# Will this change to a Trainium2 kernel pass its check?

The kernel runs 3 model parts in a row (gte, moonl, ernie) on the 8 cores of one Trainium2 chip. It is written with Tile and Bass and kept as a source tree under src/, which a build step joins into one file. The check builds it, runs it in the instruction-level simulator with the race detector on, and compares the outputs with a reference. The source before the change passes.

## The change

~~~diff
--- a/src/moonl/first.py
+++ b/src/moonl/first.py
@@ -63,38 +63,40 @@
     pe.wait_ge(s.fh, 1)
     pe.wait_ge(s.xf1, 3 * GOT)
     half(k, m.mwg, 4)
+def pe_up(k):
+    half(k, k.m.mwu, 5)
 def pe(k):
     pe, m, s = k.nc.tensor, k.m, k.s
-    half(k, m.mwu, 5)
-    side.pe_squares(k)
     pe.wait_ge(s.fa, 2)
     out = k.bank.f32(6, 8 * COLS).rearrange("p (m c) -> p m c", m=8)
     for f in range(len(HIDDEN)):
         for i in range(8):
             last = pe.matmul(out[:, i], m.mwd[:, f, i * 128 : i * 128 + 128], m.fhid[:, f, :], start=f == 0 and i == 0, stop=f == len(HIDDEN) - 1 and i == 7)
-        k.fill(1)
     last.then_inc(s.fd, 1)
-    k.fill(26)
+    side.pe_mean(k)
+    side.pe_squares(k)
+    k.fill(32)
     side.pe_rows(k)
 def act(k):
     act, m, s = k.nc.scalar, k.m, k.s
     act.preload_act_table(CFG.FUNC)
-    side.act_squares(k)
     act.wait_ge(s.fg, 1)
     act.activation(m.fact[:], k.bank.f32(4, len(HIDDEN) * COLS), CFG.FUNC).then_inc(s.fa, 1)
     act.preload_act_table_set(TABLES)
-    side.act_rstd(k)
-def dve(k):
+def dve_hidden(k):
     dve, m, s = k.nc.vector, k.m, k.s
     dve.wait_ge(s.fg, 2)
     dve.wait_ge(s.fa, 1)
     dve.tensor_tensor(m.fhid[:].rearrange("p f c -> p (f c)"), m.fact[:], k.bank.f32(5, len(HIDDEN) * COLS), op=ALU.mult).then_inc(s.fa, 1)
+def dve(k):
+    dve, m, s = k.nc.vector, k.m, k.s
     dve.wait_ge(s.fd, 1)
     dve.tensor_copy(m.fpart[:].rearrange("p b (m n) -> p b m n", m=8), down(k)).then_inc(s.fp, 1)
     for j, x in enumerate((0, 1)):
         b = SLOT.index(x)
         dve.tensor_tensor(columns(m.fu[:, j]), columns(residual(k)[:, b]), down(k)[:, b], op=ALU.add).then_inc(s.fs, 1)
     flat = lambda ap: ap.rearrange("p j n -> p (j n)")
+    side.dve_center(k)
     side.dve_out(k)
     for x in range(1, 4):
         dve.wait_ge(s.fs, x + 1)
--- a/src/moonl/oproj.py
+++ b/src/moonl/oproj.py
@@ -1,4 +1,4 @@
-from src.common import exchange, warm
+from src.common import exchange
 from src.common.consts import col
 from src.common.exchange import GOT
 from src.common.isa import ALU, cast
@@ -23,21 +23,21 @@
     for r in range(8):
         last = pe.transpose(k.bank.bf(6, 512)[:, 64 * r : 64 * r + 64], m.mixR[:, r, :], k.c.id[:64, :64])
     last.then_inc(s.mtd, 1)
-    warm.keep(k, 2, 1)
+    first.pe_gate(k)
     pe.wait_ge(s.mtd, 4)
     for j in range(8):
         for r in range(8):
             last = pe.matmul(out(k)[:, j, :], m.mwo[:, r, j * 128 : j * 128 + 128], m.mixT[:, r, :], start=r == 0, stop=r == 7)
     last.then_inc(s.op, 1)
-    first.pe_gate(k)
+    first.pe_up(k)
     rms_pe(k, 2, 2, m.sq2[:], k.bank.f32(1, 64), range(8))
-    side.pe_mean(k)
 def act(k):
     m, s = k.m, k.s
     first.act_norm(k)
     keys.act(k, keys.LATE)
     k.nc.scalar.wait_ge(s.mtd, 3)
     k.nc.scalar.copy(m.mixT[:].rearrange("p r n -> p (r n)"), k.bank.bf(6, 512)).then_inc(s.mtd, 1)
+    first.act(k)
     k.nc.scalar.wait_ge(s.rx, 2)
     rms_act(k, 2, 2, m.x2[:], m.sq2[:], m.rs2[:], k.bank.f32(1, 64), 8, k.c.eps[:, 1:2])
 def dve(k):
@@ -52,8 +52,8 @@
         dve.tensor_tensor(m.x2[:, a : b + 1], out(k)[:, a : b + 1], x(k, a, b), op=ALU.add).then_inc(s.rx, 1)
     dve.wait_ge(s.rx, 2)
     dve.tensor_tensor(m.xg2[:], m.x2[:], cast(col(k, "moonl_g_m"), 64), op=ALU.mult).then_inc(s.ng, 1)
+    first.dve_hidden(k)
     rms_dve(k, 2, 2, m.xg2[:], m.rs2[:], m.h2[:, 0])
-    side.dve_center(k)
 def pool(k):
     first.pool_send(k)
     k.nc.gpsimd.wait_ge(k.s.no, H2)
--- a/src/schedule.py
+++ b/src/schedule.py
@@ -39,9 +39,9 @@
     items += [gate(s.s_x1, 3 * SENT)] + out_w + gate_up[:3]
     items += [gate(s.s_part, 3 * SENT), gate(s.gt, 4)] + gate_up[3:] + keys[:3]
     items += [gate(s.s_lat, 4 * SENT), gate(s.up, 4)] + keys[3:] + [gate(s.mz, 1)] + down_w + e_loads.key_value_w(k)
-    items += [gate(s.vp, 4)] + values[:3] + [gate(s.s_mmix, SENT)] + e_keys.gates(gate, s, 8) + queries[:2]
-    items += [gate(s.s_h2, 3 * SENT)] + e_keys.gates(gate, s, len(e_keys.GROUPS)) + queries[2:]
-    last = [gate(s.s_f2, 4 * SENT)] + values[3:] + e_loads.out_w(k)
+    items += [gate(s.vp, 4)] + values[:3] + [gate(s.s_mmix, SENT), gate(s.fh, 1)] + e_keys.gates(gate, s, 8) + queries[:2]
+    items += e_keys.gates(gate, s, len(e_keys.GROUPS)) + queries[2:]
+    last = [gate(s.s_h2, 3 * SENT), gate(s.s_f2, 4 * SENT)] + values[3:] + e_loads.out_w(k)
     return items, last + e_loads.gate_w(k) + e_loads.up_w(k) + e_loads.down_w(k)
 def sp(k):
     nc, s = k.nc, k.s
@@ -140,7 +140,8 @@
     m_ahead.act_exp(k)
     attention.act(k, k.ma)
     m_oproj.act(k)
-    m_first.act(k)
+    g_side.act_squares(k)
+    g_side.act_rstd(k)
     e_qkv.act(k)
     m_mlp.act_up(k, (0,))
     e_attn.act(k)
~~~

## Review

The diff moves the gate and up products of src/moonl/first.py and the gte side work against src/moonl/oproj.py. This look, taken from the first hunk, asks which banks, semaphores and tiles pe_gate and pe use in src/moonl/first.py, and what surrounds them.

~~~text
$ cat -n src/moonl/first.py | sed -n '1,80p'
1	from src.common import exchange
2	from src.common.consts import col
3	from src.common.exchange import GOT
4	from src.common.isa import ALU, BF, F32, cast, spread
5	from src.common.norms import TABLES, rms_act, rms_pe
6	from src.common.stream import landed
7	from src.ernie import keys
8	from src.gte import side
9	from src.moonl.config import CFG, FIRST, HIDDEN
10	from src.moonl.inp import x
11	SLOT = (1, 0, 2, 3)
12	OWN = SLOT.index(0)
13	N = 8 * FIRST
14	COLS = len(SLOT) * FIRST
15	def normed(k):
16	    return k.m.hF[:, :, 0 : N // 2].bitcast(BF).rearrange("p b (t n) -> p b t n", t=8)
17	def residual(k):
18	    return k.m.hF[:, :, N // 2 : N // 2 + N]
19	def down(k):
20	    return k.bank.f32(6, 8 * COLS).rearrange("p (m b n) -> p b m n", m=8, b=len(SLOT))
21	def columns(ap):
22	    return ap.rearrange("p (t n) -> p t n", t=8)
23	def own(k):
24	    return columns(residual(k)[:, OWN])
25	def dve_residual(k, out):
26	    dve = k.nc.vector
27	    dve.wait_ge(k.s.fw, 5)
28	    for a, b in ((0, 6), (6, 8)):
29	        dve.tensor_tensor(own(k)[:, a:b], out[:, a:b, 0:FIRST], x(k, a, b - 1)[:, :, 0:FIRST], op=ALU.add).then_inc(k.s.fx, 1)
30	def act_norm(k):
31	    act, m, s = k.nc.scalar, k.m, k.s
32	    act.wait_ge(s.fx, 2)
33	    rms_act(k, 2, 1, own(k), columns(m.fsq[:]), m.frs[:], k.bank.f32(3, FIRST, at=480), 8, k.c.eps[:, 1:2])
34	def pe_squares(k):
35	    rms_pe(k, 2, 1, columns(k.m.fsq[:]), k.bank.f32(3, FIRST, at=480), range(8))
36	def dve_norm(k):
37	    dve, m, s = k.nc.vector, k.m, k.s
38	    dve.wait_ge(s.fx, 2)
39	    dve.tensor_tensor(columns(m.fxg[:]), own(k), cast(col(k, "moonl_g_m"), FIRST), op=ALU.mult).then_inc(s.ng, 1)
40	    dve.wait_ge(s.ng, 4)
41	    dve.wait_ge(s.nr, 4)
42	    dve.tensor_tensor(normed(k)[:, OWN], columns(m.fxg[:]), spread(m.frs[:], 1, 8), op=ALU.mult).then_inc(s.fh, 1)
43	def pool_send(k):
44	    m, s = k.m, k.s
45	    k.nc.gpsimd.wait_ge(s.fh, 1)
46	    exchange.to_die(k, [(x, m.hF[:, SLOT.index(x)], m.hF[:, OWN], s.xf1) for x in range(1, 4)], s.sent)
47	def pool_clear(k):
48	    k.nc.gpsimd.wait_ge(k.s.op, 1)
49	    k.nc.gpsimd.memset(k.m.mwd[:, 5], 0.0).then_inc(k.s.mz, 1)
50	    k.nc.gpsimd.memset(k.m.land1[:].bitcast(F32), 0.0).then_inc(k.s.mz, 1)
51	def half(k, w, b):
52	    out = k.bank.f32(b, len(HIDDEN) * COLS).rearrange("p (f b n) -> p f b n", f=len(HIDDEN), b=len(SLOT))
53	    for f, first in enumerate(HIDDEN):
54	        for t in range(8):
55	            last = k.nc.tensor.matmul(out[:, f], w[:, t, first : first + 128], normed(k)[:, :, t, :], start=t == 0, stop=t == 7)
56	    last.then_inc(k.s.fg, 1)
57	def pe_gate(k):
58	    pe, m, s = k.nc.tensor, k.m, k.s
59	    for name in ("mwg", "mwu", "mwd"):
60	        landed(k, pe, name)
61	    pe.wait_ge(s.kev_a, len(keys.ON_ACT))
62	    pe.wait_ge(s.kev_d, len(keys.ON_DVE))
63	    pe.wait_ge(s.fh, 1)
64	    pe.wait_ge(s.xf1, 3 * GOT)
65	    half(k, m.mwg, 4)
66	def pe(k):
67	    pe, m, s = k.nc.tensor, k.m, k.s
68	    half(k, m.mwu, 5)
69	    side.pe_squares(k)
70	    pe.wait_ge(s.fa, 2)
71	    out = k.bank.f32(6, 8 * COLS).rearrange("p (m c) -> p m c", m=8)
72	    for f in range(len(HIDDEN)):
73	        for i in range(8):
74	            last = pe.matmul(out[:, i], m.mwd[:, f, i * 128 : i * 128 + 128], m.fhid[:, f, :], start=f == 0 and i == 0, stop=f == len(HIDDEN) - 1 and i == 7)
75	        k.fill(1)
76	    last.then_inc(s.fd, 1)
77	    k.fill(26)
78	    side.pe_rows(k)
79	def act(k):
80	    act, m, s = k.nc.scalar, k.m, k.s
~~~

Bank use is shown: half writes bank 4 or 5, down bank 6, norm squares bank 3. Lines 59-60 make pe_gate wait for mwg, mwu and mwd, while pool_clear at 47-50 waits s.op before incrementing s.mz. An unchanged line in the diff of src/schedule.py has gate(s.mz, 1) ahead of down_w. Where do down_w, its gate and pool_clear stand in src/schedule.py?

~~~text
$ cat -n src/schedule.py | sed -n '20,99p'
20	from src.gte import turn as g_turn
21	from src.moonl import ahead as m_ahead
22	from src.moonl import attn as m_attn
23	from src.moonl import first as m_first
24	from src.moonl import inp as m_inp
25	from src.moonl import lift as m_lift
26	from src.moonl import loads as m_loads
27	from src.moonl import mlp as m_mlp
28	from src.moonl import oproj as m_oproj
29	from src.moonl import plan as m_plan
30	from src.moonl import proj as m_proj
31	from src.moonl import reorder as m_reorder
32	from src.moonl import rows as m_rows
33	def loads(k):
34	    s, gate = k.s, stream.gate
35	    out_w, gate_up, down_w, keys, queries, values = m_loads.out_w(k), m_loads.gate_up_w(k), m_loads.down_w(k), e_loads.keys(k), e_loads.queries(k), e_loads.values(k)
36	    m_queries = m_loads.queries(k)
37	    items = g_loads.own(k) + m_queries[:6]
38	    items += [gate(s.s_mix, 2 * SENT)] + m_queries[6:] + m_loads.latent(k)
39	    items += [gate(s.s_x1, 3 * SENT)] + out_w + gate_up[:3]
40	    items += [gate(s.s_part, 3 * SENT), gate(s.gt, 4)] + gate_up[3:] + keys[:3]
41	    items += [gate(s.s_lat, 4 * SENT), gate(s.up, 4)] + keys[3:] + [gate(s.mz, 1)] + down_w + e_loads.key_value_w(k)
42	    items += [gate(s.vp, 4)] + values[:3] + [gate(s.s_mmix, SENT)] + e_keys.gates(gate, s, 8) + queries[:2]
43	    items += [gate(s.s_h2, 3 * SENT)] + e_keys.gates(gate, s, len(e_keys.GROUPS)) + queries[2:]
44	    last = [gate(s.s_f2, 4 * SENT)] + values[3:] + e_loads.out_w(k)
45	    return items, last + e_loads.gate_w(k) + e_loads.up_w(k) + e_loads.down_w(k)
46	def sp(k):
47	    nc, s = k.nc, k.s
48	    first = g_loads.inputs(k) + g_loads.out_w(k) + g_loads.gate_w(k) + g_loads.up_w(k) + g_loads.down_w(k)
49	    sizes = []
50	    stream.issue(k, first, sizes, bound=None)
51	    k.pid = nc.sync.partition_id()
52	    rest, last = loads(k)
53	    k.at = stream.places(first + rest + last)
54	    stream.issue(k, rest, sizes)
55	    stream.issue(k, last, sizes, stream.CALM)
56	    nc.sync.wait_ge(s.rw, 3)
57	    nc.sync.wait_ge(s.l0, 2 * FIRST_GOT)
58	    nc.sync.nop().then_inc(s.done0, 1)
59	def pool(k):
60	    nc, s = k.nc, k.s
61	    consts.pool(k)
62	    g_qkv.pool_fill(k)
63	    g_turn.pool(k)
64	    g_qkv.pool(k, k.g.wkh, k.g.wk, "wk")
65	    g_qkv.pool(k, k.g.wqh, k.g.wq, "wq")
66	    exchange.hello(k)
67	    consts.pool_loads(k)
68	    attention.pool(k, k.ga)
69	    g_attn.pool(k)
70	    g_oproj.pool(k)
71	    m_reorder.pool(k)
72	    m_first.pool_clear(k)
73	    g_mlp.pool(k)
74	    m_inp.pool(k)
75	    m_proj.pool(k)
76	    m_lift.pool(k)
77	    g_rows.pool(k)
78	    g_side.pool_parts(k)
79	    attention.pool(k, k.ma)
80	    e_mlp.clear(k)
81	    g_side.pool_sum(k)
82	    m_attn.pool(k)
83	    m_oproj.pool(k)
84	    m_first.pool(k)
85	    e_oproj.pool(k)
86	    m_mlp.pool(k, (0, 1, 2))
87	    m_rows.pool(k)
88	    e_mlp.pool(k)
89	    m_rows.pool_done(k)
90	    for sem, sends in ((s.s_mpart, 3), (s.s_f2, 4), (s.sent, 18)):
91	        nc.gpsimd.wait_ge(sem, sends * SENT)
92	def pe(k):
93	    k.pid_pe = k.nc.tensor.partition_id()
94	    k.nc.tensor.wait_ge(k.s.ones, 1)
95	    warm.keep(k, 6, 7)
96	    g_turn.pe(k, (0, 1, 2))
97	    g_turn.pe_biases(k)
98	    g_turn.pe_tables(k)
99	    g_qkv.pe(k, 0)
~~~

pool_clear at line 72 stands before m_proj.pool and attention.pool(k, k.ma), so its s.op wait is likely met by an earlier gte increment; line 41 gates down_w on s.mz early. This look, from the last hunk of the diff in src/schedule.py, asks in which order PE, ACT and DVE call the moonl, gte and ernie parts.

~~~text
$ cat -n src/schedule.py | sed -n '99,178p'
99	    g_qkv.pe(k, 0)
100	    g_turn.pe(k, (3, 4))
101	    g_qkv.pe(k, 1)
102	    g_qkv.pe(k, 2)
103	    g_qkv.pe_values(k)
104	    g_attn.pe(k, k.ga)
105	    g_turn.pe_own(k)
106	    params.pe(k)
107	    g_oproj.pe(k)
108	    g_mlp.pe(k)
109	    m_inp.pe(k)
110	    m_proj.pe(k)
111	    g_rows.pe(k)
112	    g_side.pe_down(k)
113	    e_keys.pe(k, e_keys.EARLY)
114	    m_lift.pe(k)
115	    m_attn.pe(k, k.ma)
116	    m_oproj.pe(k)
117	    k.fill.give(m_mlp.steps(k))
118	    m_first.pe(k)
119	    e_qkv.pe(k)
120	    e_attn.pe(k)
121	    e_oproj.pe(k)
122	    e_mlp.pe(k)
123	    m_rows.pe(k)
124	    e_mlp.pe_down(k)
125	    e_mlp.finish_pe(k)
126	def act(k):
127	    consts.act_loads(k)
128	    k.nc.scalar.preload_act_table_set("natural_log_exp_and_others")
129	    g_turn.act(k)
130	    g_qkv.act(k)
131	    attention.act(k, k.ga)
132	    g_turn.act_own(k)
133	    g_oproj.act(k)
134	    g_mlp.act(k)
135	    m_inp.act(k)
136	    m_proj.act(k)
137	    g_side.act_parts(k)
138	    e_keys.act(k, e_keys.EARLY)
139	    m_lift.act(k)
140	    m_ahead.act_exp(k)
141	    attention.act(k, k.ma)
142	    m_oproj.act(k)
143	    m_first.act(k)
144	    e_qkv.act(k)
145	    m_mlp.act_up(k, (0,))
146	    e_attn.act(k)
147	    m_mlp.act_up(k, (1, 2))
148	    e_oproj.act(k)
149	    m_mlp.act_parts(k, (0, 1, 2))
150	    e_mlp.act(k)
151	    m_rows.act(k)
152	    e_mlp.act_part(k)
153	    e_mlp.finish_act(k)
154	def dve(k):
155	    k.pid_dve = k.nc.vector.partition_id()
156	    g_turn.dve(k)
157	    g_qkv.dve(k)
158	    attention.dve(k, k.ga)
159	    params.dve(k)
160	    g_oproj.dve(k)
161	    g_mlp.dve(k)
162	    m_inp.dve(k)
163	    g_side.dve_hidden(k)
164	    m_proj.dve(k)
165	    g_rows.dve(k)
166	    e_keys.dve(k, e_keys.EARLY)
167	    m_lift.dve(k)
168	    m_ahead.dve_max(k)
169	    attention.dve(k, k.ma)
170	    m_oproj.dve(k)
171	    m_first.dve(k)
172	    e_qkv.dve(k)
173	    g_side.dve_rows(k)
174	    m_mlp.dve_up(k, (0,))
175	    e_qkv.dve_turn(k)
176	    e_attn.dve(k)
177	    e_attn.dve_mix(k)
178	    m_mlp.dve_up(k, (1, 2))
~~~

The orders of PE and ACT are now shown, and that of DVE as far as line 178. This look follows the calls side.pe_mean, side.pe_squares, side.pe_rows, side.dve_center, side.act_squares and side.act_rstd in the diff, imported from src.gte at line 8 of src/moonl/first.py. Which tiles and banks do they use, side.pe_rows apart?

~~~text
$ cat -n src/gte/side.py | sed -n '1,80p'
1	from src.common import exchange, norms
2	from src.common.consts import col
3	from src.common.exchange import GOT
4	from src.common.isa import ALU
5	from src.gte.config import CFG, HIDDEN, SIDE
6	COLS = 4 * SIDE
7	RUN, PART, SUMS = 5, 4, 3
8	def hidden(k, bank):
9	    return k.bank.f32(bank, len(HIDDEN) * COLS)
10	def down(k):
11	    return k.bank.f32(0, 6 * COLS).rearrange("p (m x n) -> p x m n", m=6, x=4)
12	def first_half(k, w, bank, sem):
13	    out = hidden(k, bank).rearrange("p (f x n) -> p f x n", f=len(HIDDEN), x=4)
14	    for f, first in enumerate(HIDDEN):
15	        for t in range(6):
16	            last = k.nc.tensor.matmul(out[:, f], w[:, t, first : first + 128], k.g.x1S[:, :, t, :], start=t == 0, stop=t == 5)
17	    last.then_inc(sem, 1)
18	def pe_gate(k):
19	    k.nc.tensor.wait_ge(k.s.no, norms.X1S)
20	    k.nc.tensor.wait_ge(k.s.xs1, 3 * GOT)
21	    first_half(k, k.g.wg, 2, k.s.gt)
22	def pe_up(k):
23	    first_half(k, k.g.wu, 3, k.s.up)
24	def act_gate(k):
25	    k.nc.scalar.wait_ge(k.s.gt, len(CFG.GROUPS) + 1)
26	    k.nc.scalar.activation(k.g.actS[:], hidden(k, 2), CFG.FUNC).then_inc(k.s.ga, 1)
27	def dve_hidden(k):
28	    dve, g, s = k.nc.vector, k.g, k.s
29	    dve.wait_ge(s.up, len(CFG.GROUPS) + 1)
30	    dve.wait_ge(s.ga, len(CFG.GROUPS) + 1)
31	    dve.tensor_tensor(g.hidS[:].rearrange("p f n -> p (f n)"), g.actS[:], hidden(k, 3), op=ALU.mult).then_inc(s.hd, 1)
32	def pe_down(k):
33	    pe, g, s = k.nc.tensor, k.g, k.s
34	    pe.wait_ge(s.hd, len(CFG.GROUPS) + 1)
35	    out = k.bank.f32(0, 6 * COLS).rearrange("p (m c) -> p m c", m=6)
36	    for m in range(6):
37	        for f in range(6):
38	            last = pe.matmul(out[:, m], g.wd[:, f, m * 128 : m * 128 + 128], g.hidS[:, f, :], start=f == 0, stop=f == 5)
39	    last.then_inc(s.dn, 1)
40	def act_parts(k):
41	    act, g, s = k.nc.scalar, k.g, k.s
42	    act.wait_ge(s.dn, RUN)
43	    act.copy(g.partS[:].rearrange("p x (m n) -> p x m n", m=6), down(k)[:, 1:4])
44	    act.copy(g.ownS[:], down(k)[:, 0]).then_inc(s.pt, 1)
45	def pool_parts(k):
46	    g, s = k.g, k.s
47	    k.nc.gpsimd.wait_ge(s.pt, PART)
48	    exchange.to_die(k, [(x, g.psumS[:, x - 1], g.partS[:, x - 1], s.xps) for x in range(1, 4)], s.sent)
49	def received(k):
50	    return k.g.psumS[:].rearrange("p x (t n) -> p x t n", t=6)
51	def pool_sum(k):
52	    pool, g, s = k.nc.gpsimd, k.g, k.s
53	    pool.wait_ge(s.no, norms.X1F)
54	    pool.wait_ge(s.xps, 3 * GOT)
55	    for j, more in enumerate((g.ownS[:], received(k)[:, 0], received(k)[:, 1])):
56	        if j:
57	            pool.wait_ge(s.su, SUMS + j)
58	        pool.tensor_tensor(g.x1F[:], g.x1F[:], more, op=ALU.add).then_inc(s.su, 1)
59	def dve_total(k):
60	    k.nc.vector.wait_ge(k.s.su, SUMS + 3)
61	    norms.ln_dve_sum(k, k.g.x1F[:], received(k)[:, 2], k.g.zbS[:], k.g.zS[:])
62	def sums(k):
63	    return k.bank.f32(6, SIDE, at=256), k.bank.f32(1, SIDE, at=256)
64	def pe_mean(k):
65	    norms.ln_pe_mean(k, [(k.s.zb, 3, k.g.zbS[:])], sums(k)[0])
66	def dve_center(k):
67	    norms.ln_dve_center(k, 2, 3, k.g.zS[:], k.g.cS[:], sums(k)[0])
68	def act_squares(k):
69	    norms.ln_act_squares(k, 2, k.g.cS[:], k.g.sqS[:])
70	def pool_gain(k):
71	    norms.ln_pool(k, 2, 3, k.g.cS[:], k.g.xgS[:], col(k, "gte_g_m"))
72	def pe_squares(k):
73	    norms.ln_pe_squares(k, 2, 3, k.g.sqS[:], sums(k)[1])
74	def act_rstd(k):
75	    norms.ln_act_rstd(k, 2, 3, 768, k.g.rsS[:], sums(k)[1], k.c.eps[:, 0:1])
76	def dve_out(k):
77	    norms.ln_dve_out(k, 2, 3, k.g.cS[:], k.g.xgS[:], k.g.rsS[:], col(k, "gte_b_m"), ((k.g.y0S[:], slice(0, SIDE)),))
78	def turned(k):
79	    return k.bank.bf(6, 768, rows=(0, SIDE))
80	def pe_rows(k):
~~~

side.py line 63 puts the mean in bank 6 at 256 and the squares in bank 1 at 256, while first.py line 20 spreads down over bank 6 with 8 * COLS columns. How large are FIRST, SIDE and HIDDEN, and who else writes or reads banks 1, 4, 5 and 6?

~~~text
$ grep -rnE '^(FIRST|SIDE|HIDDEN|COLS)\b|, FIRST, |bank\.(f32|bf)\((1|4|5|6|k|b)\b|def (f32|bf)\(' src
src/gte/side.py:6:COLS = 4 * SIDE
src/gte/side.py:63:    return k.bank.f32(6, SIDE, at=256), k.bank.f32(1, SIDE, at=256)
src/gte/side.py:79:    return k.bank.bf(6, 768, rows=(0, SIDE))
src/gte/turn.py:15:    return k.bank.bf(6 + j, 640)
src/gte/turn.py:31:        last = pe.transpose(k.bank.bf(4, 2, at=2 * part), k.c.b_rows[:, 128 * part : 128 * part + 128], k.c.id[:2, :2])
src/gte/turn.py:45:        last = pe.transpose(k.bank.bf(1, 480)[:, 80 * t : 80 * t + 80], g.xo[:, t * 128 : t * 128 + 128], k.c.id[:80, :80])
src/gte/turn.py:67:    nc.vector.tensor_copy(c.qkb[:], k.bank.bf(4, 4)).then_inc(s.par, 1)
src/gte/turn.py:77:    k.nc.scalar.copy(k.g.xoT[:].rearrange("p t n -> p (t n)"), k.bank.bf(1, 480)).then_inc(k.s.own, 1)
src/gte/config.py:6:HIDDEN = [128 * f for f in range(6)]
src/gte/attn.py:18:        return k.bank.f32(4 + (5 * h + i) % 2, 320)
src/gte/attn.py:33:        return k.bank.f32(6 + h % 2, 195).rearrange("p (x d) -> p x d", d=65)
src/gte/plan.py:23:SIDE = {
src/ernie/config.py:2:COLS = SEQ * GROUP
src/ernie/mlp.py:28:    act.activation(e.eact[:], k.bank.f32(4, 72), ACT.Silu).then_inc(s.eh, 1)
src/ernie/mlp.py:37:    dve.tensor_tensor(e.ehid[:].rearrange("p f n -> p (f n)"), e.eact[:], k.bank.f32(5, 72), op=ALU.mult).then_inc(s.eh, 1)
src/ernie/mlp.py:60:        last = pe.matmul(k.bank.f32(6, 192), k.c.id[:], e.parts[:, r, :], start=r == 0, stop=r == 7)
src/ernie/mlp.py:65:            last = pe.transpose(k.bank.bf(4 + half, 512, rows=(0, 24))[:, t * 128 : t * 128 + 128], e.yT[:, 4 * half + t, :], k.c.id[:])
src/ernie/mlp.py:72:    dve.tensor_tensor(out, k.bank.f32(6, 192).rearrange("p (t i r) -> p t i r", t=8, r=8), e.x2A[:].rearrange("p r (t i) -> p t i r", t=8), op=ALU.add).then_inc(s.ey, 1)
src/ernie/mlp.py:74:    dve.tensor_copy(e.erows[:, 0:512], k.bank.bf(4, 512, rows=(0, 24))).then_inc(s.done2, 1)
src/ernie/mlp.py:78:    act.copy(e.erows[:, 512:1024], k.bank.bf(5, 512, rows=(0, 24))).then_inc(s.done2, 1)
src/ernie/attn.py:7:    return k.bank.f32(b, COLS * n).rearrange("p (t c) -> p t c", c=COLS)
src/ernie/attn.py:11:    new = k.bank.f32(5, COLS)
src/ernie/attn.py:23:    pe.transpose(k.bank.f32(4, 128, rows=(0, COLS)), e.m1[:], k.c.id_f[:]).then_inc(s.ep, 1)
src/ernie/attn.py:32:        last = pe.matmul(k.bank.f32(4, COLS), k.c.ones[:], e.pT[:, t, :], start=t == 0, stop=t == NK - 1)
src/ernie/attn.py:38:            last = pe.matmul(k.bank.f32(6, COLS)[:, 8 * j : 8 * j + 8], e.vc[:, j, t, :], e.pT[:, t, 8 * j : 8 * j + 8], start=t == 0, stop=t == NK - 1)
src/ernie/attn.py:47:    act.activation(e.pn[:], k.bank.f32(5, COLS), ACT.Exp, scale=SCALE).then_inc(s.ew, 1)
src/ernie/attn.py:54:    dve.tensor_tensor(e.m1[:], e.m1[:], k.bank.f32(5, COLS), op=ALU.max).then_inc(s.em, 1)
src/ernie/attn.py:58:    dve.tensor_reduce(e.m3[:], k.bank.f32(4, 128, rows=(0, COLS)), axis=AX.X, op=ALU.max).then_inc(s.em, 1)
src/ernie/attn.py:67:    dve.tensor_tensor(e.tot[:], k.bank.f32(4, COLS), e.pn[:], op=ALU.add).then_inc(s.en, 1)
src/ernie/attn.py:71:    dve.tensor_tensor(e.pvn[:], k.bank.f32(6, COLS), e.pvn[:], op=ALU.add).then_inc(s.en, 1)
src/ernie/qkv.py:22:    ps = k.bank.f32(4, 60).rearrange("p (j s n) -> p j s n", j=10, s=2)
src/ernie/qkv.py:31:    pe.matmul(k.bank.f32(5, 54), k.c.swap_f[:], e.qk[:, 0:9].rearrange("p j n -> p (j n)"), start=True, stop=True).then_inc(s.ep, 1)
src/ernie/qkv.py:43:    dve.tensor_copy(e.qk[:].rearrange("p j n -> p (j n)"), k.bank.f32(4, 60)).then_inc(s.er, 1)
src/ernie/qkv.py:48:    dve.scalar_tensor_tensor(e.eq6[:].rearrange("p j n -> p (j n)"), k.bank.f32(5, 54), k.c.ecs[:, 1:2], e.et[:].rearrange("p j n -> p (j n)"), op0=ALU.mult, op1=ALU.add).then_inc(s.er, 1)
src/ernie/oproj.py:21:        last = pe.matmul(k.bank.f32(5, 3), k.c.ones[:], e.esq2[:, t, :], start=t == 0, stop=t == 7)
src/ernie/oproj.py:26:        last = pe.transpose(k.bank.bf(4, 1024, rows=(0, 3))[:, t * 128 : t * 128 + 128], e.eh2[:, t, :], k.c.id[:])
src/ernie/oproj.py:31:        last = pe.transpose(k.bank.bf(6, 192)[:, 24 * t : 24 * t + 24], e.h2R[:, t * 128 : t * 128 + 128], k.c.id[:24, :24])
src/ernie/oproj.py:38:    act_rstd(k, k.bank.f32(5, 3), 1024, k.c.eps[:, 1:2], 7, e.ers2[:])
src/ernie/oproj.py:56:    dve.tensor_copy(e.hrow[:], k.bank.bf(4, 1024, rows=(0, 3))).then_inc(s.er3, 1)
src/ernie/oproj.py:60:    dve.tensor_copy(e.h2A[:].rearrange("p t n -> p (t n)"), k.bank.bf(6, 192)).then_inc(s.er3, 1)
(71 lines in all)
~~~

The list of 71 lines was cut at 40 and showed gte HIDDEN as six parts but no value of FIRST or SIDE, nor the moonl banks. Sums in bank 6 at 256 are safe beside down only if 8 * 4 * FIRST stays at or below 256. Where are FIRST, SIDE and moonl HIDDEN set?

~~~text
$ grep -rnE '\b(FIRST|SIDE)\b.*=|= .*\b(FIRST|SIDE) |HIDDEN = |^(FIRST|SIDE|PLACES)|def (bank|f32|bf|keep|give|fill|__call__)\b|import .*(FIRST|SIDE)' src
src/gte/side.py:5:from src.gte.config import CFG, HIDDEN, SIDE
src/gte/side.py:63:    return k.bank.f32(6, SIDE, at=256), k.bank.f32(1, SIDE, at=256)
src/gte/config.py:5:MAIN, SIDE = 64, 16
src/gte/config.py:6:HIDDEN = [128 * f for f in range(6)]
src/gte/plan.py:23:SIDE = {
src/gte/oproj.py:5:from src.gte.config import MAIN, SIDE
src/ernie/mlp.py:2:from src.common.exchange import FIRST_GOT
src/ernie/attn.py:5:def bank(k, part):
src/ernie/keys.py:12:def bank(k, g):
src/moonl/first.py:9:from src.moonl.config import CFG, FIRST, HIDDEN
src/moonl/first.py:29:        dve.tensor_tensor(own(k)[:, a:b], out[:, a:b, 0:FIRST], x(k, a, b - 1)[:, :, 0:FIRST], op=ALU.add).then_inc(k.s.fx, 1)
src/moonl/first.py:33:    rms_act(k, 2, 1, own(k), columns(m.fsq[:]), m.frs[:], k.bank.f32(3, FIRST, at=480), 8, k.c.eps[:, 1:2])
src/moonl/first.py:35:    rms_pe(k, 2, 1, columns(k.m.fsq[:]), k.bank.f32(3, FIRST, at=480), range(8))
src/moonl/first.py:39:    dve.tensor_tensor(columns(m.fxg[:]), own(k), cast(col(k, "moonl_g_m"), FIRST), op=ALU.mult).then_inc(s.ng, 1)
src/moonl/config.py:4:HIDDEN = [128 * f for f in range(5)] + [576]
src/moonl/config.py:6:FIRST = 3
src/moonl/rows.py:2:from src.common.exchange import FIRST_GOT
src/moonl/plan.py:24:FIRST = stack(BEYOND, BEYOND + 768 + 1536, ("hF", (P, 4, 36), F32), ("frecv", (P, 3, 2, 24), BF), ("fact", (P, 72), F32), ("fhid", (P, 6, 12), BF), ("fpart", (P, 4, 24), BF), ("fu", (P, 2, 24), F32))
src/moonl/plan.py:25:FIRST_END = FIRST["fu"][0] + 192
src/moonl/plan.py:26:FIRST_NORM = stack(FIRST["fact"][0], FIRST["fhid"][0], ("fsq", (P, 24), BF), ("fxg", (P, 24), F32), ("frs", (P, 3), F32))
src/moonl/lift.py:3:from src.moonl.config import FIRST
src/moonl/lift.py:38:    dve.tensor_copy(m.mqF[:].rearrange("p h (r i) -> p h r i", i=FIRST), m.qA[:].rearrange("p r (h n) -> p h r n", h=2)[:, :, :, 0:FIRST])
src/moonl/ahead.py:4:from src.moonl.config import FIRST, SCALE
src/moonl/ahead.py:13:    return k.bank.f32(3, 8 * FIRST, at=400).rearrange("p (t n) -> p t n", t=8)
src/schedule.py:4:from src.common.exchange import FIRST_GOT, SENT
src/common/warm.py:2:def keep(k, n, bank):
src/common/arena.py:25:    def f32(self, bank, cols, rows=(0, P), at=0):
src/common/arena.py:27:    def bf(self, bank, cols, rows=(0, P), at=0):
src/common/mlp.py:3:def bank(k, cfg, b, j):
src/common/fill.py:10:    def give(self, steps):
src/common/fill.py:12:    def __call__(self, n):
src/common/exchange.py:4:FIRST_BITS = {1: 16, 2: 16, 3: 16, 4: 8, 5: 8, 6: 8, 7: 8}
src/common/exchange.py:5:FIRST_GOT = sum(FIRST_BITS.values())
~~~

FIRST is 3 and SIDE is 16. This look follows the diff's hunks in src/moonl/oproj.py, where first.pe_gate, first.act and first.dve_hidden are moved. Which banks do out(k), the transposes and rms_pe use there, and what do PE, ACT and DVE wait for on each side?

~~~text
$ cat -n src/moonl/oproj.py | sed -n '1,70p'
1	from src.common import exchange, warm
2	from src.common.consts import col
3	from src.common.exchange import GOT
4	from src.common.isa import ALU, cast
5	from src.common.norms import H2, rms_act, rms_dve, rms_pe
6	from src.common.stream import landed
7	from src.ernie import keys
8	from src.gte import side
9	from src.moonl import ahead, first
10	from src.moonl.inp import x
11	def out(k):
12	    return k.bank.f32(0, 512).rearrange("p (t n) -> p t n", t=8)
13	def pe(k):
14	    pe, m, s = k.nc.tensor, k.m, k.s
15	    landed(k, pe, "mwo")
16	    pe.wait_ge(s.dg, 16)
17	    pe.wait_ge(s.nm, 5)
18	    ahead.pe_out(k)
19	    keys.pe(k, keys.LATE[0:2])
20	    first.pe_squares(k)
21	    keys.pe(k, keys.LATE[2:])
22	    pe.wait_ge(s.xm, GOT)
23	    for r in range(8):
24	        last = pe.transpose(k.bank.bf(6, 512)[:, 64 * r : 64 * r + 64], m.mixR[:, r, :], k.c.id[:64, :64])
25	    last.then_inc(s.mtd, 1)
26	    warm.keep(k, 2, 1)
27	    pe.wait_ge(s.mtd, 4)
28	    for j in range(8):
29	        for r in range(8):
30	            last = pe.matmul(out(k)[:, j, :], m.mwo[:, r, j * 128 : j * 128 + 128], m.mixT[:, r, :], start=r == 0, stop=r == 7)
31	    last.then_inc(s.op, 1)
32	    first.pe_gate(k)
33	    rms_pe(k, 2, 2, m.sq2[:], k.bank.f32(1, 64), range(8))
34	    side.pe_mean(k)
35	def act(k):
36	    m, s = k.m, k.s
37	    first.act_norm(k)
38	    keys.act(k, keys.LATE)
39	    k.nc.scalar.wait_ge(s.mtd, 3)
40	    k.nc.scalar.copy(m.mixT[:].rearrange("p r n -> p (r n)"), k.bank.bf(6, 512)).then_inc(s.mtd, 1)
41	    k.nc.scalar.wait_ge(s.rx, 2)
42	    rms_act(k, 2, 2, m.x2[:], m.sq2[:], m.rs2[:], k.bank.f32(1, 64), 8, k.c.eps[:, 1:2])
43	def dve(k):
44	    dve, m, s = k.nc.vector, k.m, k.s
45	    first.dve_residual(k, ahead.out(k))
46	    keys.dve(k, keys.LATE[0:2])
47	    first.dve_norm(k)
48	    keys.dve(k, keys.LATE[2:])
49	    side.dve_total(k)
50	    dve.wait_ge(s.op, 2)
51	    for a, b in ((0, 5), (6, 7)):
52	        dve.tensor_tensor(m.x2[:, a : b + 1], out(k)[:, a : b + 1], x(k, a, b), op=ALU.add).then_inc(s.rx, 1)
53	    dve.wait_ge(s.rx, 2)
54	    dve.tensor_tensor(m.xg2[:], m.x2[:], cast(col(k, "moonl_g_m"), 64), op=ALU.mult).then_inc(s.ng, 1)
55	    rms_dve(k, 2, 2, m.xg2[:], m.rs2[:], m.h2[:, 0])
56	    side.dve_center(k)
57	def pool(k):
58	    first.pool_send(k)
59	    k.nc.gpsimd.wait_ge(k.s.no, H2)
60	    exchange.to_die(k, [(x, k.m.h2[:, x], k.m.h2[:, 0], k.s.xx2) for x in range(1, 4)], k.s.s_h2)
61	    side.pool_gain(k)
~~~

FIRST is 3 and SIDE 16 (moonl/config.py line 6, gte/config.py line 5), so down spans 8 * 4 * 3 = 96 columns of bank 6 and the mean 256 to 271: disjoint bytes. But pe_mean now starts a product in bank 6 while DVE may read down. What do the docs say of a bank that PE writes while another engine reads it?

~~~text
$ grep -rnE '(PSUM|psum).*(bank|start|collision|pending|zero)|(same|one|whole) bank|zero region|start=True' docs
(library or docs, not printed)
~~~

The name FIRST, printed at lines 24-26 of src/moonl/plan.py, places fact and fhid, which are now written before h2 is normalised. Which tiles share the bytes of fact, fhid, x2, sq2 and h2, and how do the stacks there overlap?

~~~text
$ cat -n src/moonl/plan.py | sed -n '1,70p'
1	from src.common.arena import ACTS, BEYOND, END, KB, LAND, LAND_END, W1, W2, W3, stack
2	from src.common.isa import BF, F32, P
3	KEEP = stack(LAND + 16 * KB, LAND_END, ("land1", (P, 4, 1024), BF), ("latA", (P, 8, 2, 64), BF), ("krA", (96, 8, 64), BF), ("qA", (96, 8, 128), BF))
4	AHEAD = stack(KEEP["latA"][0] + 6 * KB, LAND_END, ("fmixR", (3, 8, 128), BF), ("mqF", (96, 2, 24), BF), ("fw", (24, 2, 128), BF), ("fwT", (P, 2, 24), BF), ("fmix", (24, 128), BF), ("fmixT", (P, 8, 3), BF),
5	              ("fmx", (24, 2), F32), ("frc", (24, 2), F32))
6	MLP = {**stack(W1, W2, ("mwd", (P, 6, 1024), BF)), **stack(W2, W3, ("mwg", (P, 8, 704), BF), ("mwu", (P, 8, 704), BF))}
7	OUT = stack(W3 + 34 * KB, END, ("mwo", (P, 8, 1024), BF))
8	IN = stack(W3, W3 + 34 * KB, ("wq9", (P, 9, 12, 128), BF), ("wkv", (P, 8, 288), BF), ("lift", (P, 2, 2, 128), BF), ("tab", (64, 2, 16), BF), ("tab8", (64, 2, 8, 16), BF))
9	BASE = ACTS + 1152 + 768 + 1536
10	ATT = stack(
11	    BASE, BEYOND,
12	    ("msq", (P, 6, 64), BF), ("mxg", (P, 8, 64), F32), ("mrs", (P, 64), F32), ("h", (P, 8, 64), BF), ("csT", (P, 2, 64), BF), ("qn", (P, 8, 64), BF), ("qr", (P, 2, 2, 64), BF),
13	    ("mt", (P, 4, 2, 64), F32), ("kt", (64, 4, 16), F32), ("ss", (64, 1), F32), ("junk", (64, 256), BF), ("lat", (64, 256), BF), ("kr", (64, 32), BF), ("latT", (P, 2, 64), BF),
14	    ("krT", (96, 64), BF), ("latP", (P, 2, 512), BF), ("mq", (P, 2, 512), BF), ("mk", (P, 2, 512), BF), ("mv", (P, 4, 2, 65), BF), ("mpT", (P, 2, 4, 512), BF),
15	    ("mdiag", (P, 8, 128), BF), ("mmx", (P, 8), F32), ("mrc", (P, 2, 4), F32), ("mix", (P, 4, 128), BF),
16	)
17	ACT = stack(
18	    BASE, BEYOND,
19	    ("mixR", (64, 8, 128), BF), ("x2", (P, 8, 64), F32), ("xg2", (P, 8, 64), F32), ("rs2", (P, 64), F32), ("h2", (P, 4, 8, 64), BF),
20	    ("mact", (P, 2, 512), F32), ("mhid", (P, 6, 256), BF), ("mpart", (P, 3, 512), BF), ("mrecv", (P, 3, 512), BF), ("y1T", (P, 8, 64), BF),
21	)
22	LATE = {**stack(ACT["xg2"][0], ACT["rs2"][0], ("mu", (P, 512), F32)), **stack(ACT["mact"][0], ACT["mhid"][0], ("mrows", (64, 1024), BF)),
23	        **stack(ACT["mpart"][0], ACT["mrecv"][0], ("sq2", (P, 8, 64), BF)), **stack(ACT["mrecv"][0], ACT["y1T"][0], ("mixT", (P, 8, 64), BF))}
24	FIRST = stack(BEYOND, BEYOND + 768 + 1536, ("hF", (P, 4, 36), F32), ("frecv", (P, 3, 2, 24), BF), ("fact", (P, 72), F32), ("fhid", (P, 6, 12), BF), ("fpart", (P, 4, 24), BF), ("fu", (P, 2, 24), F32))
25	FIRST_END = FIRST["fu"][0] + 192
26	FIRST_NORM = stack(FIRST["fact"][0], FIRST["fhid"][0], ("fsq", (P, 24), BF), ("fxg", (P, 24), F32), ("frs", (P, 3), F32))
27	PLAN = {**KEEP, **AHEAD, **MLP, **OUT, **IN, **ATT, **ACT, **LATE, **FIRST, **FIRST_NORM}
~~~

The docs answered: 02-psum.md line 11 calls a PE write beside a DVE read of one bank and quadrant a collision, and plan.py lines 18-26 keep fact and fhid in stack FIRST, away from ACT's x2 and h2. dve_total stands before out in DVE. Does ln_pe_mean wait for anything that DVE signals after it has read down, and how do the norm counters advance?

~~~text
$ grep -rnE . src/common/norms.py
1:from src.common import warm
2:from src.common.isa import ACT, ALU, cast, spread
3:TABLES = "natural_log_exp_and_others"
4:X1M, X1S, X1, X1F, Y0, H, H2, Y0S, EH6, EH2 = range(1, 11)
5:def colsum(nc, out, ones, src, tiles, start=True, stop=True):
6:    for j, t in enumerate(tiles):
7:        last = nc.tensor.matmul(out, ones, src[:, t, :], start=start and j == 0, stop=stop and j == len(tiles) - 1)
8:    return last
9:def act_rstd(k, total, count, eps, n, rs):
10:    act, s = k.nc.scalar, k.s
11:    act.activation(rs, total, ACT.Ln, bias=eps, scale=1.0 / count).then_inc(s.nl, 1)
12:    act.wait_ge(s.nl, n + 1)
13:    act.activation(rs, rs, ACT.Exp, scale=-0.5).then_inc(s.nr, 1)
14:def ln_pe_mean(k, srcs, out):
15:    for j, (sem, count, view) in enumerate(srcs):
16:        k.nc.tensor.wait_ge(sem, count)
17:        last = colsum(k.nc, out, k.c.ones[:], view, range(view.shape[1]), j == 0, j == len(srcs) - 1)
18:    last.then_inc(k.s.ns, 1)
19:def ln_pe_squares(k, ln, rms, sq, out):
20:    k.nc.tensor.wait_ge(k.s.nq, ln + rms + 1)
21:    colsum(k.nc, out, k.c.ones[:], sq, range(sq.shape[1])).then_inc(k.s.ns, 1)
22:def ln_act_squares(k, ln, c, sq):
23:    k.nc.scalar.wait_ge(k.s.nc, ln + 1)
24:    k.nc.scalar.activation(sq, c, ACT.Square).then_inc(k.s.nq, 1)
25:def ln_act_rstd(k, ln, rms, count, rs, out, eps):
26:    k.nc.scalar.wait_ge(k.s.ns, 2 * ln + rms + 2)
27:    act_rstd(k, out, count, eps, ln + rms, rs)
28:def ln_pool(k, ln, rms, c, xg, gain):
29:    pool, s = k.nc.gpsimd, k.s
30:    pool.wait_ge(s.nc, ln + 1)
31:    pool.tensor_tensor(xg, c, cast(gain, c.shape[2]), op=ALU.mult).then_inc(s.ng, 1)
32:def ln_dve_sum(k, a, b, zb, z):
33:    k.nc.vector.tensor_tensor(zb, a, b, op=ALU.add).then_inc(k.s.zb, 1)
34:    k.nc.vector.tensor_tensor(z, a, b, op=ALU.add).then_inc(k.s.nz, 1)
35:def ln_dve_center(k, ln, rms, z, c, total):
36:    dve, s = k.nc.vector, k.s
37:    n = z.shape[1]
38:    dve.wait_ge(s.ns, 2 * ln + rms + 1)
39:    dve.wait_ge(s.nz, ln + 1)
40:    dve.scalar_tensor_tensor(c, spread(total, 1, n), -1.0 / (128 * n), z, op0=ALU.mult, op1=ALU.add).then_inc(s.nc, 1)
(62 lines in all)
~~~

This look follows 02-psum.md line 11, which named the collision of a PE write with a DVE read in one bank, as pe_mean and down may meet in bank 6. Does the simulator or the race detector treat two accesses to one PSUM bank at disjoint columns as a conflict, and by what granularity?

~~~text
$ grep -rnE '(race|simulat|MultiCoreSim|detector).*(bank|PSUM|psum|collision)|(bank|PSUM|psum|collision).*(race|simulat|detector)|PSUM_COLLISION|psum_collision' docs
(library or docs, not printed)
~~~

Both answers: side.py line 65 and norms.py lines 14-18 give pe_mean one wait, s.zb, which ln_dve_sum raises in dve_total before out is read; 02-psum.md line 206 says unordered accesses by two engines to one bank and quadrant are reported whatever their bytes, unless Tile orders them. Does src take its banks and instructions through Tile's automatic ordering, or through a critical section?

~~~text
$ grep -rnE 'psum|critical|TileContext|tc\.|alloc_|self\.(nc|bank|banks)\b|\.zb\b|\bs\.fd\b' src
src/gte/side.py:48:    exchange.to_die(k, [(x, g.psumS[:, x - 1], g.partS[:, x - 1], s.xps) for x in range(1, 4)], s.sent)
src/gte/side.py:50:    return k.g.psumS[:].rearrange("p x (t n) -> p x t n", t=6)
src/gte/side.py:65:    norms.ln_pe_mean(k, [(k.s.zb, 3, k.g.zbS[:])], sums(k)[0])
src/gte/mlp.py:27:    norms.ln_pe_mean(k, [(s.zb, 2, tiles(g.vb[:])), (s.xp1_3, GOT, tiles(g.psum[:, 2]))], mean[:, 0:MAIN])
src/gte/mlp.py:41:    act.copy(g.vb[:], g.u[:]).then_inc(s.zb, 1)
src/gte/mlp.py:49:    mlp.sum_dve(k, CFG, g.x1[:].rearrange("p t n -> p (t n)"), g.psum, g.u[:], (s.xp1_1, s.xp1_2, s.xp1_3), 0)
src/gte/mlp.py:55:    dve.tensor_tensor(z, tiles(g.u[:]), tiles(g.psum[:, 2]), op=ALU.add).then_inc(s.nz, 1)
src/gte/mlp.py:62:        exchange.to_die(k, [(x, g.psum[:, x - 1], g.part[:, x - 1], arrived)], s.s_part)
src/gte/plan.py:21:    ("psum", (P, 3, 384), BF), ("u", (P, 384), F32), ("vb", (P, 384), BF), ("mT", (P, 6, 80), BF),
src/gte/plan.py:26:    **stack(LAST, ACTS_END, ("partS", (P, 3, 96), BF), ("psumS", (P, 3, 96), BF)),
src/gte/oproj.py:32:    norms.ln_pe_mean(k, [(s.zb, 1, g.zb[:])], mean)
src/gte/oproj.py:54:    norms.ln_dve_sum(k, out(k), g.xoT[:], g.zb[:], g.z[:])
src/moonl/first.py:76:    last.then_inc(s.fd, 1)
src/moonl/first.py:92:    dve.wait_ge(s.fd, 1)
src/schedule.py:191:    nc = tc.nc
src/schedule.py:199:    with tc.tile_critical(name="layers", done=done):
src/schedule.py:204:    with tc.If(k.pid == 0):
src/common/arena.py:11:    return SimpleNamespace(**{n: nc.alloc_sbuf_tensor_at(n, list(shape), dtype, offset=off) for n, (off, shape, dtype) in plan.items()})
src/common/arena.py:24:        self.all = nc.alloc_psum_tensor("banks", [P, 8 * BANK], F32)
src/common/sems.py:18:    s = SimpleNamespace(**{n: tc.alloc_semaphore(n) for n in NAMES})
src/common/sems.py:19:    s.ring = [tc.alloc_semaphore(f"ring{i}") for i in range(RING)]
src/common/norms.py:33:    k.nc.vector.tensor_tensor(zb, a, b, op=ALU.add).then_inc(k.s.zb, 1)
src/common/norms.py:49:def rms_act(k, ln, rms, x, sq, rs, psum, tiles, eps):
src/common/norms.py:53:    act_rstd(k, psum, 128 * tiles, eps, ln + rms, rs)
src/common/norms.py:54:def rms_pe(k, ln, rms, sq, psum, tiles):
src/common/norms.py:57:    colsum(nc, psum, k.c.ones[:], sq, tiles).then_inc(s.ns, 1)
~~~

The last lines answered: arena.py line 24 takes the banks as one raw PSUM tensor and schedule.py line 199 runs the layers in a Tile critical section, so the hand-written semaphores order bank 6. The s.zb increments are side.py's through norms.py line 33, gte/oproj.py line 54 and gte/mlp.py line 41; none follows the down reads. The query and value load destinations under the moved s.s_h2 gate stay unread. Does the check report a bank 6 conflict?

## Verdict

1. The change moves moonl's gate product ahead of the output product and its up product ahead of the h2 norm's product, and places side.pe_mean after the down product; dve_center follows the down reads.
2. Before: oproj.py line 34 wrote the mean in bank 6, and dve_center (line 56) read it. pe_squares in first.py line 69 needs s.nq, hence s.nc (norms.py 20-24, 40), so the down product followed that read.
3. Now: PE increments s.fd after down and enters pe_mean. Its one wait is s.zb at 3 (side.py 65, norms.py 14-18), raised in dve_total, oproj.py line 49. DVE waits s.fd, then reads down for fpart and fu. Nothing makes pe_mean wait for those three reads.
4. The bytes are disjoint: down has 8 * 4 * 3 = 96 columns, the mean has 256 to 271. But the bank rule in 02-psum.md line 206 goes by bank and quadrant. Tile does not help: critical section (schedule.py 199). This weighs most and likely fires.
5. Deadlock: pe_gate needs mwd, gated by s.mz; pool_clear stands early in Pool (schedule.py 72) and DVE waits s.op at 2, so an earlier s.op likely frees it. dve_center precedes DVE's waits for later s.fs, so Pool's gain is not blocked there.
6. fact and fhid lie in FIRST, apart from x2 and h2 (plan.py 18-26). Norm order stays rms 2, then side.
7. Open: destinations of queries[2:], now without the s.s_h2 gate; weighed lighter.

Forecast: data race.

## The check

~~~text
tile_stack_gte_moonl_ernie.py: 47 modules, 2211 lines
E   concourse.bass_interp.WorkerRaceCondition: Worker process crashed during simulation: 1 (exit code 1), 2 (exit code 1), 3 (exit code 1), 4 (exit code 1), 5 (exit code 1), 6 (exit code 1), 7 (exit code 1), 8 (exit code 1)
E   Worker 1 raised bass_rust.PsumBankConflict: PSUM bank conflict (core 0): DVE READ(banks) and the earlier PE WRITE(banks) both use PSUM bank 6, partitions 0-31, and nothing orders them: the earlier instruction is PE instruction #1252 and engine DVE is only synchronized with PE instructions through #1246. Two engines may not access one 2048-byte PSUM bank within the same 32-partition quadrant at the same time, reads included and whether or not their bytes overlap (here partitions 0-127 on PE and 0-127 on DVE): the bank is one single-ported RAM per partition and the hardware does not arbitrate. On trn2 the NEFF runs to completion and NRT reports TRAINIUM_NC_ERROR_TYPE_PSUM_COLLISION (NRT_EXEC_COMPLETED_WITH_ERR, code 1004), a colliding read can return corrupted data and a colliding Activation or DVE write is mostly dropped; measured for every pairing of a PE write, an Activation read or write and a DVE read or write in one block, clean across quadrants and across banks. Order the two with a semaphore wait, or put them on different banks. (neuron-cc's scheduler fences such pairs, in 
E   Prior Instruction I-9314 :  PE Matmult out=[dt.float32@banks_set+3328:[[4096, 128], [1, 16]]] in=[dt.bfloat16@timed_kernel/zbS_166_set+80:[[96, 128], [1, 16]], dt.bfloat16@timed_kernel/ones_97_set:[[128, 128], [1, 128]]] start_tensor_calc=False stop_tensor_calc=True tile_size=(128, 128) tile_position=(0, 0)  update:S[ns]++1 layer=timed_kernel
E   Current Instruction I-10613 : DVE TensorCopy wait:S[fd]>=1 out=[dt.bfloat16@timed_kernel/fpart_238_set:[[96, 128], [1, 96]]] in=[dt.float32@banks_set+3072:[[4096, 128], [3, 4], [12, 8], [1, 3]]]  update:S[fp]++1 layer=timed_kernel
E   Prior WRITE AP: PhysicalAccessPattern(ap=[[4096, 128], [1, 16]], offset=3328, dtype=dt.float32, dynamic_ap_info=None, memref='banks', memsetref='banks_set', shape_register=None, bass_ap=None)
E   Current READ AP: PhysicalAccessPattern(ap=[[4096, 128], [3, 4], [12, 8], [1, 3]], offset=3072, dtype=dt.float32, dynamic_ap_info=None, memref='banks', memsetref='banks_set', shape_register=None, bass_ap=None)
E   Prior Instruction Traceback:
E     File "test_sim_stack_gte_moonl_ernie.py", line 1161, in test_tile_stack_gte_moonl_ernie
E       _rtest()
E     File "test_sim_stack_gte_moonl_ernie.py", line 867, in test_tile_stack_gte_moonl_ernie
E       _ret = tile_stack_gte_moonl_ernie_kernel(tc, ins, outs)
E     File "src/main.py:6, in tile_stack_gte_moonl_ernie_kernel
E       schedule__run(tc, ins, outs)
E     File "src/schedule.py:202, in schedule__run
E       program(k)
E     File "src/schedule.py:118, in schedule__pe
E       moonl_first__pe(k)
E     File "src/moonl/first.py:76, in moonl_first__pe
E       gte_side__pe_mean(k)
E     File "src/gte/side.py:65, in gte_side__pe_mean
E       common_norms__ln_pe_mean(k, [(k.s.zb, 3, k.g.zbS[:])], gte_side__sums(k)[0])
E     File "src/common/norms.py:17, in common_norms__ln_pe_mean
E       last = common_norms__colsum(k.nc, out, k.c.ones[:], view, range(view.shape[1]), j == 0, j == len(srcs) - 1)
E     File "src/common/norms.py:7, in common_norms__colsum
E       last = nc.tensor.matmul(out, ones, src[:, t, :], start=start and j == 0, stop=stop and j == len(tiles) - 1)
E   Current Instruction Traceback:
E     File "test_sim_stack_gte_moonl_ernie.py", line 1161, in test_tile_stack_gte_moonl_ernie
E       _rtest()
E     File "test_sim_stack_gte_moonl_ernie.py", line 867, in test_tile_stack_gte_moonl_ernie
E       _ret = tile_stack_gte_moonl_ernie_kernel(tc, ins, outs)
E     File "src/main.py:6, in tile_stack_gte_moonl_ernie_kernel
E       schedule__run(tc, ins, outs)
E     File "src/schedule.py:202, in schedule__run
E       program(k)
E     File "src/schedule.py:172, in schedule__dve
E       moonl_first__dve(k)
E     File "src/moonl/first.py:94, in moonl_first__dve
E       dve.tensor_copy(m.fpart[:].rearrange("p b (m n) -> p b m n", m=8), moonl_first__down(k)).then_inc(s.fp, 1)
E   (The other workers' errors are in this exception's `raised`, and on stderr.)
1 failed
~~~

## Finding the cause

The check did report it: PE's mean at float32 element 3328 of the banks and DVE's fpart copy at element 3072 are both in bank 6, with nothing ordering them. Banks 4 and 5 are read for fact and fhid before s.fa reaches 2, which PE awaits before pe_mean. To weigh another bank for the mean, which banks and waits do the m_mlp.steps that k.fill emits use?

~~~text
$ grep -rnE . src/moonl/mlp.py
1:from src.common import exchange, mlp, norms
2:from src.common.exchange import GOT
3:from src.common.isa import ALU
4:from src.moonl.config import CFG
5:G0, D0, P0, U0 = 4, 5, 4, 6
6:def steps(k):
7:    pe, m, s = k.nc.tensor, k.m, k.s
8:    pe.wait_ge(s.no, norms.H2)
9:    pe.wait_ge(s.xx2, 3 * GOT)
10:    for g in range(len(CFG.GROUPS)):
11:        yield from mlp.up_steps(k, CFG, m.h2[:], m.mwg, m.mwu, g, G0)
12:    yield from mlp.down_steps(k, CFG, m.mhid, m.mwd, G0)
13:def act_up(k, groups, back=True):
14:    k.nc.scalar.preload_act_table(CFG.FUNC)
15:    for g in groups:
16:        mlp.up_act(k, CFG, k.m.mact, g, G0)
17:    if back:
18:        k.nc.scalar.preload_act_table_set(norms.TABLES)
19:def act_parts(k, runs):
20:    for j in runs:
21:        mlp.part_act(k, CFG, k.m.mpart, j, D0)
22:def dve_up(k, groups):
23:    for g in groups:
24:        mlp.up_dve(k, CFG, k.m.mact, k.m.mhid, g, G0)
25:def dve_own(k):
26:    mlp.own_dve(k, CFG, k.m.x2[:].rearrange("p t n -> p (t n)"), k.m.mu[:], D0)
27:def dve_sum(k):
28:    m, s = k.m, k.s
29:    mlp.sum_dve(k, CFG, m.mu[:], m.mrecv, m.mu[:], (s.xp2_1, s.xp2_2, s.xp2_3), U0 + 1)
30:def dve_last(k):
31:    dve, m, s = k.nc.vector, k.m, k.s
32:    x = CFG.ORDER[2]
33:    dve.wait_ge(s.su, U0 + 3)
34:    dve.wait_ge((s.xp2_1, s.xp2_2, s.xp2_3)[x - 1], GOT)
35:    dve.tensor_tensor(m.y1T[:].rearrange("p t n -> p (t n)"), m.mu[:], m.mrecv[:, x - 1], op=ALU.add).then_inc(s.y1, 1)
36:def pool(k, runs):
37:    m, s = k.m, k.s
38:    for j in runs:
39:        x = CFG.ORDER[j]
40:        k.nc.gpsimd.wait_ge(s.pt, P0 + j + 1)
(41 lines in all)
~~~

This look follows side.pe_rows, called after k.fill(32) in the diff, and pe_squares above it; the rest of src/gte/side.py was not shown. What does pe_rows wait for before it writes bank 6, and does any other line there use the first of the two sums?

~~~text
$ cat -n src/gte/side.py | sed -n '60,110p'
60	    k.nc.vector.wait_ge(k.s.su, SUMS + 3)
61	    norms.ln_dve_sum(k, k.g.x1F[:], received(k)[:, 2], k.g.zbS[:], k.g.zS[:])
62	def sums(k):
63	    return k.bank.f32(6, SIDE, at=256), k.bank.f32(1, SIDE, at=256)
64	def pe_mean(k):
65	    norms.ln_pe_mean(k, [(k.s.zb, 3, k.g.zbS[:])], sums(k)[0])
66	def dve_center(k):
67	    norms.ln_dve_center(k, 2, 3, k.g.zS[:], k.g.cS[:], sums(k)[0])
68	def act_squares(k):
69	    norms.ln_act_squares(k, 2, k.g.cS[:], k.g.sqS[:])
70	def pool_gain(k):
71	    norms.ln_pool(k, 2, 3, k.g.cS[:], k.g.xgS[:], col(k, "gte_g_m"))
72	def pe_squares(k):
73	    norms.ln_pe_squares(k, 2, 3, k.g.sqS[:], sums(k)[1])
74	def act_rstd(k):
75	    norms.ln_act_rstd(k, 2, 3, 768, k.g.rsS[:], sums(k)[1], k.c.eps[:, 0:1])
76	def dve_out(k):
77	    norms.ln_dve_out(k, 2, 3, k.g.cS[:], k.g.xgS[:], k.g.rsS[:], col(k, "gte_b_m"), ((k.g.y0S[:], slice(0, SIDE)),))
78	def turned(k):
79	    return k.bank.bf(6, 768, rows=(0, SIDE))
80	def pe_rows(k):
81	    pe, s = k.nc.tensor, k.s
82	    pe.wait_ge(s.fs, 2)
83	    pe.wait_ge(s.no, norms.Y0S)
84	    for t in range(6):
85	        last = pe.transpose(turned(k)[:, t * 128 : t * 128 + 128], k.g.y0S[:, t, :], k.c.id[:])
86	    last.then_inc(s.rwp, 1)
87	def dve_rows(k):
88	    dve, g, s = k.nc.vector, k.g, k.s
89	    dve.wait_ge(s.rwp, 2)
90	    dve.tensor_copy(g.rows[64:80], turned(k)).then_inc(s.rw, 1)
91	    dve.wait_ge(s.rw, 2)
92	    dve.tensor_copy(g.land0[:, 0, :], g.rows[:]).then_inc(s.rw, 1)
93	def pool_rows(k):
94	    k.nc.gpsimd.wait_ge(k.s.rw, 2)
95	    exchange.to_first(k, [k.g.land0[64:80, r, :] for r in range(8)], k.g.rows[64:80], k.s.l0)
~~~

The diff drops the s.s_h2 gate before queries[2:], which was left open. This look follows e_loads.queries and e_loads.values from the diff's hunk in src/schedule.py. Which tensors do these loads fill?

~~~text
$ grep -rnE . src/ernie/loads.py
1:from concourse import bass
2:from src.common.stream import by_row, load, pieces
3:def cache(k, name, dst, source):
4:    half = k.pid % 2
5:    src = k.ins[source][:, :, :, :].rearrange("(i c x) h (p t) d -> c x h i p t d", c=4, x=2, p=128)[bass.ds(k.pid // 2, 1)].squeeze(0)
6:    return [load(name, dst[:, 3 * j + i], src[bass.ds(core, 1), bass.ds(half, 1), i].squeeze(0).squeeze(0))
7:            for j, core in enumerate((half, 1 - half)) for i in range(3)]
8:def keys(k):
9:    out = cache(k, "kc", k.e.kc, "ernie_k_past")
10:    return out[:3] + [("kc2", dst, src) for _, dst, src in out[3:]]
11:def values(k):
12:    return cache(k, "vc", k.e.vc, "ernie_v_past")
13:def key_value_w(k):
14:    return pieces("ewk", k.e.ewk[:], by_row(k, "ernie_w_k"), 8) + pieces("ewv", k.e.ewv[:], by_row(k, "ernie_w_v"), 8)
15:def down_w(k):
16:    return pieces("ewd", k.e.ewd[:], by_row(k, "ernie_w_down"), 3)
17:def queries(k):
18:    return pieces("ewq", k.e.ewq[:], by_row(k, "ernie_w_q"), 2)
19:def out_w(k):
20:    return pieces("ewo", k.e.ewo[:], by_row(k, "ernie_w_o"), 2)
21:def gate_w(k):
22:    return pieces("ewg", k.e.ewg[:], by_row(k, "ernie_w_gate"), 4)
23:def up_w(k):
24:    return pieces("ewu", k.e.ewu[:], by_row(k, "ernie_w_up"), 4)
~~~

The destinations of the query loads must be compared with the bytes of h2 and its neighbours. This look follows the names e_loads and e_keys to the ernie tree. Where does the plan of ernie place its query, key and value tensors?

~~~text
$ grep -rnE . src/ernie/plan.py
1:from src.common.arena import END, KB, LAST, W0, W1, W2, W3, stack
2:from src.common.isa import BF, F32, P
3:from src.moonl import plan as moonl
4:LATER = moonl.KEEP["latA"][0]
5:KEEP = {**stack(LATER, LATER + 2 * KB, ("h2R", (24, 1024), BF)), **stack(LATER + 2 * KB, LATER + 5 * KB, ("parts", (P, 8, 192), BF)), **stack(LATER + 5 * KB, LATER + 6 * KB, ("x2A", (P, 8, 24), F32))}
6:KEYS = stack(W0, W1, ("kc", (P, 6, 11, 128), BF))
7:QUERIES = stack(W0, W0 + 22 * KB, ("ewq", (P, 8, 1024), BF), ("ewu", (P, 8, 384), BF))
8:GATE = stack(W0 + 22 * KB, W1, ("ewg", (P, 8, 384), BF))
9:CACHE = stack(W3, W3 + 34 * KB, ("kT", (P, 66, 128), BF), ("vc", (P, 6, 11, 128), BF))
10:SMALL = stack(W2 + 22 * KB, W3, ("ewk", (P, 8, 128), BF), ("ewv", (P, 8, 128), BF), ("ewd", (P, 3, 1024), BF), ("hrow", (3, 1024), BF))
11:OUT = stack(W3 + 34 * KB, END, ("ewo", (P, 8, 1024), BF))
12:PARTNER = stack(moonl.BASE, moonl.ACT["x2"][0], ("x6", (P, 2, 8, 3), BF), ("xoR", (P, 8, 3), F32))
13:ACTS = stack(
14:    moonl.FIRST_END, LAST,
15:    ("esq", (P, 2, 8, 3), BF), ("exg", (P, 2, 8, 3), F32), ("ers", (P, 6), F32), ("eh6", (P, 2, 8, 3), BF), ("qk", (P, 10, 6), F32), ("et", (P, 9, 6), F32), ("eq6", (P, 9, 6), BF),
16:    ("m1", (P, 48), F32), ("m2", (P, 48), F32), ("m3", (48, 1), F32), ("dg", (48, 48), BF), ("pT", (P, 11, 48), BF), ("pn", (P, 48), F32), ("pvn", (P, 48), F32), ("tot", (P, 48), F32),
17:    ("emix", (P, 48), BF), ("xoS", (P, 8, 3), F32), ("ex2", (P, 8, 3), F32), ("esq2", (P, 8, 3), BF), ("exg2", (P, 8, 3), F32), ("ers2", (P, 3), F32), ("eh2", (P, 8, 3), BF), ("h2A", (P, 8, 24), BF),
18:    ("eact", (P, 72), F32), ("ehid", (P, 3, 24), BF), ("epart", (P, 192), BF), ("yT", (P, 8, 24), BF),
19:)
20:ROWS = stack(moonl.ACT["mhid"][0], moonl.ACT["mpart"][0], ("erows", (24, 1024), BF))
21:PLAN = {**KEEP, **KEYS, **QUERIES, **GATE, **CACHE, **SMALL, **OUT, **PARTNER, **ACTS, **ROWS}
~~~

The gates in e_keys stand between the loads, and keys.pe writes banks before pe_gate. This look follows keys from the imports of src/moonl/first.py and src/moonl/oproj.py. Which banks do the late keys use, and which waits do the gates and the evictions set?

~~~text
$ cat -n src/ernie/keys.py | sed -n '1,60p'
1	from src.common.stream import landed
2	GROUPS = [list(range(g, min(g + 4, 66))) for g in range(0, 66, 4)]
3	EARLY, LATE = range(8), range(8, len(GROUPS))
4	BANKS = {EARLY: (4, 5, 6, 7), LATE: (2, 4, 7, 5)}
5	ON_DVE = (0, 2, 4, 6, 9, 11, 13, 15)
6	ON_ACT = tuple(g for g in range(len(GROUPS)) if g not in ON_DVE)
7	HALF = 8
8	def where(g):
9	    part = next(x for x in BANKS if g in x)
10	    banks, i = BANKS[part], g - part[0]
11	    return banks[i % len(banks)], g - len(banks) if i >= len(banks) else None
12	def bank(k, g):
13	    return k.bank.f32(where(g)[0], 128 * len(GROUPS[g]))
14	def gates(gate, s, n):
15	    return [gate(sem, sum(g < n for g in groups)) for sem, groups in ((s.kev_d, ON_DVE), (s.kev_a, ON_ACT))]
16	def copied(k, engine, g):
17	    for sem, groups in ((k.s.kev_d, ON_DVE), (k.s.kev_a, ON_ACT)):
18	        if g in groups:
19	            engine.wait_ge(sem, groups.index(g) + 1)
20	def pe(k, part):
21	    pe, e, s = k.nc.tensor, k.e, k.s
22	    for g in part:
23	        if g == EARLY[0]:
24	            landed(k, pe, "kc")
25	            pe.wait_ge(s.lx, 1)
26	            pe.wait_ge(s.lz, 1)
27	            pe.wait_ge(s.rw, 1)
28	        if g == HALF:
29	            landed(k, pe, "kc2")
30	        copied(k, pe, where(g)[1])
31	        for x, n in enumerate(GROUPS[g]):
32	            last = pe.matmul(bank(k, g)[:, 128 * x : 128 * x + 128], e.kc[:, n // 11, n % 11, :], k.c.id[:], start=True, stop=True)
33	        last.then_inc(s.kp, 1)
34	def take(k, engine, copy, sem, groups, part):
35	    for g in part:
36	        if g in groups:
37	            engine.wait_ge(k.s.kp, g + 1)
38	            first = GROUPS[g][0]
39	            copy(k.e.kT[:, first : first + len(GROUPS[g])].rearrange("p t n -> p (t n)"), bank(k, g)).then_inc(sem, 1)
40	def act(k, part):
41	    take(k, k.nc.scalar, k.nc.scalar.copy, k.s.kev_a, ON_ACT, part)
42	def dve(k, part):
43	    take(k, k.nc.vector, k.nc.vector.tensor_copy, k.s.kev_d, ON_DVE, part)
~~~

ernie/plan.py lines 6-8 put ewq on kc, and the key gates cover it, so the lost s.s_h2 gate is no hazard; pe_rows waits for s.fs at 2 before bank 6. The later mean keeps zS and zbS alive longer. This look follows SIDE, printed at line 23 of src/gte/plan.py: what else lies on the side tiles' bytes?

~~~text
$ cat -n src/gte/plan.py | sed -n '1,40p'
1	from src.common.arena import ACTS, ACTS_END, BEYOND, KB, LAND, LAST, W0, W1, W2, W3, stack
2	from src.common.isa import BF, F32, P
3	KEEP = stack(LAND, LAND + 16 * KB, ("land0", (80, 8, 768), BF), ("recv", (40, 8, 192), BF))
4	MLP = stack(W0, W1, ("wg", (P, 6, 768), BF), ("wu", (P, 6, 768), BF), ("wd", (P, 6, 768), BF))
5	WO = stack(W1, W2, ("woA", (P, 4, 768), BF), ("woB", (P, 2, 768), BF))
6	IN = stack(
7	    W2, W3,
8	    ("x", (P, 5, 768), BF), ("cs", (P, 2, 5, 32), BF), ("cs4", (P, 5, 2, 128), BF), ("wq", (P, 6, 192), BF), ("wk", (P, 6, 192), BF), ("wv", (P, 6, 192), BF),
9	    ("wqh", (P, 6, 2, 128), BF), ("wkh", (P, 6, 2, 128), BF), ("bv", (1, 192), BF), ("xT", (P, 6, 640), BF),
10	)
11	ATT = stack(
12	    ACTS, ACTS_END,
13	    ("mix", (P, 3, 192), BF), ("cosT", (P, 640), BF), ("sinT", (P, 640), BF), ("raw", (P, 3, 2, 320), BF), ("q", (P, 2, 320), BF), ("qm", (P, 640), BF), ("kk", (P, 2, 640), BF), ("t", (P, 2, 2, 320), BF),
14	    ("v", (P, 5, 3, 65), BF), ("pT", (P, 2, 5, 384), BF), ("diag", (P, 8, 128), BF), ("mx", (P, 8), F32), ("rc", (P, 2, 3), F32),
15	)
16	OWN = stack(ACTS_END - 3 * KB, ACTS_END, ("xo", (80, 768), BF), ("xoT", (P, 6, 80), BF))
17	ACT = stack(
18	    ACTS + 1152, BEYOND,
19	    ("y0M", (P, 6, 64), BF), ("rows", (80, 768), BF), ("zb", (P, 6, 80), BF), ("z", (P, 6, 80), F32), ("c", (P, 6, 80), F32), ("xg", (P, 6, 80), F32), ("sq", (P, 6, 80), BF),
20	    ("rs", (P, 80), F32), ("x1", (P, 6, 64), F32), ("x1M", (P, 4, 6, 64), BF), ("act", (P, 2, 512), F32), ("hid", (P, 6, 256), BF), ("part", (P, 3, 384), BF),
21	    ("psum", (P, 3, 384), BF), ("u", (P, 384), F32), ("vb", (P, 384), BF), ("mT", (P, 6, 80), BF),
22	)
23	SIDE = {
24	    **stack(BEYOND, LAST, ("x1S", (P, 4, 6, 16), BF), ("actS", (P, 384), F32), ("hidS", (P, 6, 64), BF), ("x1F", (P, 6, 16), F32), ("ownS", (P, 6, 16), F32), ("zbS", (P, 6, 16), BF), ("zS", (P, 6, 16), F32),
25	            ("cS", (P, 6, 16), F32), ("xgS", (P, 6, 16), F32), ("sqS", (P, 6, 16), BF), ("rsS", (P, 16), F32), ("y0S", (P, 6, 16), BF)),
26	    **stack(LAST, ACTS_END, ("partS", (P, 3, 96), BF), ("psumS", (P, 3, 96), BF)),
27	}
28	PLAN = {**KEEP, **MLP, **WO, **IN, **ATT, **OWN, **ACT, **SIDE}
~~~

The steps in src/moonl/mlp.py lines 6-12 come from src/common/mlp.py, whose bank helper was printed at line 3 there. Bank 5 is considered for the mean: which banks does up_steps write, and what does it wait for before it reuses one?

~~~text
$ grep -rnE . src/common/mlp.py
1:from src.common.isa import ALU
2:SLOTS = 4
3:def bank(k, cfg, b, j):
4:    n = SLOTS * cfg.TOK
5:    return k.bank.f32(b, n, at=j * n)
6:def whole(k, cfg, b, g):
7:    return k.bank.f32(b, len(cfg.GROUPS[g]) * SLOTS * cfg.TOK)
8:def out(k, cfg, slot):
9:    return k.bank.f32(cfg.DOWN + slot, cfg.KT * cfg.TOK)
10:def up_steps(k, cfg, xp, wg, wu, g, g0):
11:    pe, s = k.nc.tensor, k.s
12:    if g >= 2:
13:        pe.wait_ge(s.hd, g0 + g - 1)
14:    for w, b, sem in ((wg, g % 2, s.gt), (wu, 2 + g % 2, s.up)):
15:        for j, f in enumerate(cfg.GROUPS[g]):
16:            first = cfg.TILES[f]
17:            dst = bank(k, cfg, b, j).rearrange("p (s n) -> p s n", s=SLOTS)
18:            for t in range(cfg.KT):
19:                last = pe.matmul(dst, w[:, t, first : first + 128], xp[:, :, t, :], start=t == 0, stop=t == cfg.KT - 1)
20:                if t == cfg.KT - 1 and f == cfg.GROUPS[g][-1]:
21:                    last.then_inc(sem, 1)
22:                yield
23:def up_act(k, cfg, buf, g, g0):
24:    act, s = k.nc.scalar, k.s
25:    src = whole(k, cfg, g % 2, g)
26:    act.wait_ge(s.gt, g0 + g + 1)
27:    if g >= 2:
28:        act.wait_ge(s.hd, g0 + g - 1)
29:    act.activation(buf[:, g % 2, : src.shape[1]], src, cfg.FUNC).then_inc(s.ga, 1)
30:def up_dve(k, cfg, buf, hid, g, g0):
31:    dve, s = k.nc.vector, k.s
32:    src, tiles = whole(k, cfg, 2 + g % 2, g), cfg.GROUPS[g]
33:    dve.wait_ge(s.up, g0 + g + 1)
34:    dve.wait_ge(s.ga, g0 + g + 1)
35:    dst = hid[:, tiles[0] : tiles[-1] + 1, :].rearrange("p m n -> p (m n)")
36:    dve.tensor_tensor(dst, buf[:, g % 2, : src.shape[1]], src, op=ALU.mult).then_inc(s.hd, 1)
37:def down_steps(k, cfg, hid, wd, g0):
38:    pe, s = k.nc.tensor, k.s
39:    for slot in cfg.ORDER:
40:        ps = out(k, cfg, slot)
(66 lines in all)
~~~

The lines answered: common/mlp.py line 14 puts up_steps in banks g % 2 and 2 + g % 2, and side tiles begin at BEYOND with x1S and actS (2304 bytes, the span FIRST is given), so neither blocks a move of the mean. Bank 5 was last read by DVE in dve_hidden, whose increment PE awaits through s.fa. Does the check pass with the mean in bank 5?

The message names bank 6: PE wrote the mean of zbS (norms.py line 7 through side.py line 65) while DVE's fpart copy of down, first.py line 94, was ordered only behind an earlier PE instruction. PE increments s.fd with the last down product and goes straight into side.pe_mean; its s.zb wait is met from dve_total, earlier in DVE. The columns 256 to 271 and 0 to 95 are disjoint, but a bank and quadrant count as one. The change's side.pe_mean(k) after last.then_inc(s.fd, 1) set it off; before, dve_center had read the mean ahead of the down product. Bank 5 is free there: PE awaits s.fa at 2, the second increment following DVE's read of it, and pe_squares keeps later PE writes behind dve_center.

~~~diff
--- a/src/gte/side.py
+++ b/src/gte/side.py
@@ -60,7 +60,7 @@
     k.nc.vector.wait_ge(k.s.su, SUMS + 3)
     norms.ln_dve_sum(k, k.g.x1F[:], received(k)[:, 2], k.g.zbS[:], k.g.zS[:])
 def sums(k):
-    return k.bank.f32(6, SIDE, at=256), k.bank.f32(1, SIDE, at=256)
+    return k.bank.f32(5, SIDE, at=256), k.bank.f32(1, SIDE, at=256)
 def pe_mean(k):
     norms.ln_pe_mean(k, [(k.s.zb, 3, k.g.zbS[:])], sums(k)[0])
 def dve_center(k):
~~~

The bank 6 conflict should disappear, since the mean and the down product no longer share a bank, and the order of the engines is as the change set it. The check likely passes; an unread part of ernie's use of bank 5 is the remaining doubt.

~~~text
tile_stack_gte_moonl_ernie.py: 47 modules, 2211 lines
Relative error of output 0 in the simulator: 3.686e-03
Relative error of output 1 in the simulator: 6.474e-03
Relative error of output 2 in the simulator: 8.240e-03
1 passed
~~~

## Why

In the changed src/moonl/first.py, PE increments s.fd after the down product in bank 6 and goes on to side.pe_mean, which wrote the mean of zbS into bank 6 too. Its one wait, s.zb at 3, is met from dve_total, ahead of DVE's reads of down. The check raised PsumBankConflict between that matmul and the fpart copy, though columns 256 to 271 and 0 to 95 are disjoint. With only the mean moved to bank 5, the check passed.

In these runs, the mean failed where it shared bank 6 with reads of down that nothing ordered it with; it held in the source before the change, where the down product came after dve_center's read through s.nc and s.nq, and in bank 5, which PE wrote after s.fa reached 2, behind dve_hidden's read.

Read before the verdict: src/moonl/first.py:1-80, src/schedule.py:20-99, src/schedule.py:99-178, src/gte/side.py:1-80, src/moonl/oproj.py:1-70, src/moonl/plan.py:1-70.
